# Will this change to a Trainium2 kernel pass its check?

The kernel runs 3 model parts in a row (qformer, siglip, santa) on the 8 cores of one Trainium2 chip. It is written with Tile and Bass and kept as a source tree under src/, which a build step joins into one file. The check builds it, runs it in the instruction-level simulator with the race detector on, and compares the outputs with a reference. The source before the change passes.

## The change

~~~diff
--- a/src/common/carry.py
+++ b/src/common/carry.py
@@ -16,6 +16,8 @@
             base = k.cols(name, at, n)[0:rows, :]
             a = s.dve.did(k.nc.vector.tensor_tensor(self.cols[0:rows, first : first + n], ps[0:rows, first : first + n], base, ALU.add))
         return a
+    def wide(self, n, width):
+        return self.cols[:, 0:n].unsqueeze(2).broadcast_to([128, n, width])
     def col(self, i, lo=0, hi=128):
         return self.cols[lo:hi, i : i + 1]
 
--- a/src/common/ffn.py
+++ b/src/common/ffn.py
@@ -6,10 +6,11 @@
     nc, pe, act = k.nc, s.pe, s.act
     ps = [k.arena.bank(banks[m])[0:n, 0:256] for m, n in enumerate(blocks)]
     marks = []
-    for part, (lo, hi) in enumerate(spans(x.cuts)):
+    for lo, hi in spans(x.cuts):
+        last = hi == x.cuts[-1]
         for m, n in enumerate(blocks):
-            ins = chain(nc, ps[m], [(w[:, j, 128 * m : 128 * m + n], x.block(j)) for j in range(lo, hi)], start=not part, stop=bool(part))
-            if part:
+            ins = chain(nc, ps[m], [(w[:, j, 128 * m : 128 * m + n], x.block(j)) for j in range(lo, hi)], start=lo == 0, stop=last)
+            if last:
                 a = pe.did(ins)
                 act.wait(a)
                 marks.append(act.did(nc.scalar.activation(hid[0:n, m, :], ps[m], ACT.Gelu_apprx_tanh, bias=bias(m))))
--- a/src/common/halves.py
+++ b/src/common/halves.py
@@ -7,7 +7,7 @@
         self.give = give or [put(f"{name}_give{i}", [128, hi - lo, width], BF) for i, (lo, hi) in enumerate(spans(cuts))]
         self.all = [put(f"{name}_all{i}", [128, 8, (hi - lo) * width], BF) for i, (lo, hi) in enumerate(spans(cuts))]
     def names(self):
-        return [f"{self.name}_{i}" for i in range(2)]
+        return [f"{self.name}_{i}" for i in range(len(self.all))]
     def part(self, j):
         return int(j >= self.cuts[1])
     def block(self, j):
--- a/src/common/setup.py
+++ b/src/common/setup.py
@@ -18,6 +18,9 @@
             sem = take()
             act.dma_start(out=view, in_=source).then_inc(sem, 16)
             s.counted(sem, 16, t)
+    k.act_pid = act.partition_id()
+    for t, view, source in qformer_load.value_weights(k, p):
+        k.stream.load(t, (view, source), queue=act)
     with Section(k, "setup") as s:
         k.pid = sp.partition_id()
         for i, (t, view, source) in enumerate(qformer_load.own_weights(k, p)):
@@ -32,9 +35,9 @@
         act.preload_act_table_set("natural_log_exp_and_others")
         c.fill(k, s)
         heads.zeros(k, s, p)
-        s.pool.settle()
-        s.pool.did(nc.gpsimd.memset(k.stack4.raw[:], 0.0))
-    k.act_pid = act.partition_id()
+        for stack in (k.stack3, k.stack4):
+            s.pool.settle()
+            s.pool.did(nc.gpsimd.memset(stack.raw[:], 0.0))
     qformer_load.memory(k, p, k.stream)
     qformer_load.norm_vectors(k, k.stack2)
     more_vectors(k, "vectors2", act, k.stack2)
--- a/src/common/vectors.py
+++ b/src/common/vectors.py
@@ -14,6 +14,11 @@
         assert self.used <= self.rows, name
         out = self.raw[r0 : r0 + step * (rows - 1) + 1 : step, start : start + width]
         self.parts.append((out, src.rearrange("(r w) -> r w", w=width)))
+    def reserve(self, name, n):
+        self.at[name] = (self.used, n)
+        self.used += n
+        assert self.used <= self.rows, name
+        return self.raw[self.used - n : self.used, :]
     def turn(self, k, s, bank):
         ps = k.arena.bank(bank, BF)[:, 0 : self.rows]
         a = s.pe.did(k.nc.tensor.transpose(ps, self.raw[:], k.consts.ident[0 : self.rows, 0 : self.rows]))
--- a/src/main.py
+++ b/src/main.py
@@ -4,7 +4,7 @@
     cols, rows, vec = (None, ALL), (ALL, None), (ALL,)
     spec = {"qformer_w_up": cols, "qformer_b_up": vec, "qformer_w_down": rows}
     pairs = ("core_a", "core_b")
-    spec |= {"qformer_mem": ("hbm", None), "qformer_w_ck": (None, pairs), "qformer_w_cv": (None, pairs), "qformer_b_ck": (pairs,), "qformer_b_cv": (pairs,)}
+    spec |= {"qformer_mem": ("hbm", None), "qformer_w_ck": (None, pairs), "qformer_w_cv": (None, pairs), "qformer_b_ck": (pairs,)}
     for n in ("q", "k", "v"):
         spec |= {"siglip_w_" + n: cols, "siglip_b_" + n: vec}
     past = (ALL, None, None, None)
--- a/src/qformer/layer.py
+++ b/src/qformer/layer.py
@@ -12,18 +12,19 @@
         inputs.turn_x(k, s, p)
     with Section(k, "q_self") as s:
         work = self_attention.project(k, s, p)
-        self_attention.run(k, s, p, work)
+        self_attention.run(k, s, p, work, lambda s: memory.turn(k, s, p, range(0, 1)))
     k.x.scatter("mix0", p.mix_got[0][:], p.mix_give[:])
 def first_out(k, p):
     with Section(k, "q_keys") as s:
-        memory.turn(k, s, p)
+        turned = memory.turn(k, s, p, range(1, 6))
         inputs.turn_own(k, s, p, 3, k.stack2.turn(k, s, 4))
-        memory.keys(k, s, p, 0, 4)
+        memory.keys(k, s, p, 0, 2, turned)
+        s.pe.wait(*turned.values())
     with Section(k, "q_out0") as s:
         ps, a = project(k, s, lambda c: p.w_o[:, c, :], lambda c: p.mix_got[0][:, c, :], 8, 6, 0)
         marks = []
-        fill = [lambda s: memory.keys(k, s, p, 4, 6), lambda s: memory.keys(k, s, p, 6, 8)]
-        fill += [lambda s: marks.append(memory.keys(k, s, p, 8, 11)), lambda s: memory.keys_out(k, s, p, 1, marks[0])]
+        fill = [lambda s: memory.keys(k, s, p, 2, 4), lambda s: memory.keys(k, s, p, 4, 7)]
+        fill += [lambda s: marks.append(memory.keys(k, s, p, 7, 11)), lambda s: memory.keys_out(k, s, p, 1, marks[0])]
         residual.close(k, s, p, ps, (a,), ("q_g_a", "q_b_a", None), fill)
         memory.keys_out(k, s, p, 0, marks[0])
     p.x[0].send(k)
@@ -34,8 +35,7 @@
         for give in p.v_give:
             s.hand(give, (s.act, s.act.n), (s.dve, s.dve.n))
         cross_attention.queries(k, s, p)
-        s.dve.wait(k.stack3.turn(k, s, 1))
-        s.dve.did(k.nc.vector.tensor_tensor(p.xb[:], p.xb[:], k.wide("q_b_co", 32), ALU.add))
+        k.stack3.turn(k, s, 0)
         warm(k, 6)
     k.x.within_pair("v", p.v, p.v_give)
 def cross_half(k, p):
@@ -43,13 +43,16 @@
         s.act.touch(k.attn.pT, k.attn.recip)
         s.dve.touch(k.attn.diag, k.attn.maxes, p.mix_give)
         cross_attention.run(k, s, p)
-        warm(k, 12)
+        warm(k, 7)
     k.x.scatter("mix1", p.mix_got[1][:], p.mix_give[:])
 def second_out(k, p):
     with Section(k, "q_out1") as s:
+        s.dve.wait(p.b_co.make(k, s, lambda c, j: p.w_co[:, c, 128 * j : 128 * j + 128], 8, "q_b_cv", [(0, 6, 128, "q_b_co", 0)], 3))
+        s.dve.did(k.nc.vector.tensor_tensor(p.xb[:], p.xb[:], p.b_co.wide(6, 32), ALU.add))
+        s.dve.settle()
         ps, a = project(k, s, lambda c: p.w_co[:, c, :], lambda c: p.mix_got[1][:, c, :], 8, 6, 0)
         residual.close(k, s, p, ps, (a,), ("q_g_c", "q_b_c", "q_b_down"), [lambda s: warm(k, 2), lambda s: warm(k, 3)])
-        p.b_up.make(k, s, lambda j, m: p.w_up[:, j, 128 * m : 128 * m + 128], 6, "q_b_c", [(0, 3, 128, "q_b_up", 0)], 3)
+        p.b_up.make(k, s, lambda j, m: p.w_up[:, j, 128 * m : 128 * m + 128], 6, "q_b_c", [(0, 3, 128, "q_b_up", 0)], 4)
         warm(k, 18)
         k.nc.scalar.preload_act_table_set("gelu_apprx_tanh_and_others")
     p.x[1].send(k)
--- a/src/qformer/load.py
+++ b/src/qformer/load.py
@@ -22,10 +22,15 @@
     for n in ("b_co", "g_c", "b_c", "b_down", "g_m", "b_m"):
         stack.add("q_" + n, k.ins["qformer_" + n][:], 6)
     stack.add("q_b_up", k.ins["qformer_b_up"][:], 3)
+    rows, src = stack.reserve("q_b_cv", 8), k.ins["qformer_b_cv"].rearrange("(i c) -> i c", c=192)
+    stack.parts += [(rows[0::2, :], src[:, 0:128]), (rows[1::2, 64:128], src[:, 128:192])]
+    return stack.parts
 def own_weights(k, p):
     own = own_columns(k.pid)
-    parts = [(t, t[:], blocks(k, n)[:, :, own]) for n, t in (("w_k", p.w_k), ("w_q", p.w_q), ("w_v", p.w_v))]
-    return [*parts, (p.row_v, p.row_v[:], k.ins["qformer_b_v"][own].unsqueeze(0))]
+    return [(t, t[:], blocks(k, n)[:, :, own]) for n, t in (("w_k", p.w_k), ("w_q", p.w_q))]
+def value_weights(k, p):
+    own = own_columns(k.act_pid)
+    return [(p.w_v, p.w_v[:], blocks(k, "w_v")[:, :, own]), (p.row_v, p.row_v[:], k.ins["qformer_b_v"][own].unsqueeze(0))]
 def memory(k, p, st):
     src = k.ins["qformer_mem"].rearrange("(t p) f -> p t f", p=128)
     for t, cols in zip(p.mem_nat, (slice(0, 768), slice(768, 1408))):
@@ -37,7 +42,6 @@
     out_weights(k, "w_o", p.w_o, st)
 def cross(k, p, st):
     st.load(p.w_cv, (p.w_cv[:], blocks(k, "w_cv")))
-    st.load(p.row_cv, (p.row_cv[:], k.ins["qformer_b_cv"][:].unsqueeze(0)))
     st.load(p.w_cq, (p.w_cq[:], blocks(k, "w_cq")[:, :, own_columns(k.pid)]))
 def out_weights(k, name, t, st):
     src = k.ins["qformer_" + name].rearrange("(j r) c -> r j c", r=192)
--- a/src/qformer/memory.py
+++ b/src/qformer/memory.py
@@ -4,24 +4,26 @@
 from src.qformer.plan import KEYS, TURN, VALUES
 ALU = mybir.AluOpType
 ACT = mybir.ActivationFunctionType
-def turn(k, s, p):
-    freed = []
-    for g, lo in enumerate(range(0, 11, 2)):
-        hi = min(lo + 2, 11)
+def turn(k, s, p, groups):
+    freed = {}
+    for g in groups:
+        lo, hi = 2 * g, min(2 * g + 2, 11)
         nat, first = (p.mem_nat[0], 0) if hi <= 6 else (p.mem_nat[1], 6)
-        if g >= len(TURN):
+        if g - len(TURN) in freed:
             s.pe.wait(freed[g - len(TURN)])
         views = [nat[:, t, 128 * (j - first) : 128 * (j - first) + 128] for j in range(lo, hi) for t in range(4)]
         ps, ins = turn_blocks(k, views, TURN[g % len(TURN)], 128)
         a = s.pe.did(ins)
-        line, copy = (s.dve, k.nc.vector.tensor_copy) if g % 2 else (s.act, k.nc.scalar.copy)
+        line, copy = (s.act, k.nc.scalar.copy) if g in (1, 3) else (s.dve, k.nc.vector.tensor_copy)
         line.wait(a)
-        freed.append(line.did(copy(p.memT[:, lo:hi, :].rearrange("p j (t r) -> p (j t) r", r=128), ps)))
-    s.pe.wait(*freed[-2:])
-    for bank, mark in zip(TURN, [*freed[4:6], *freed[2:4]]):
-        s.hand(bank, mark)
-def keys(k, s, p, lo, hi):
+        freed[g] = line.did(copy(p.memT[:, lo:hi, :].rearrange("p j (t r) -> p (j t) r", r=128), ps))
+        if g + len(TURN) not in groups:
+            s.hand(TURN[g % len(TURN)], freed[g])
+    return freed
+def keys(k, s, p, lo, hi, turned={}):
     for j in range(lo, hi):
+        if j % 2 == 0 and j // 2 in turned:
+            s.pe.wait(turned[j // 2])
         for h in range(2):
             ins = k.nc.tensor.matmul(k.arena.bank(KEYS[h]), lhsT=p.w_ck[:, j, 64 * h : 64 * h + 128], rhs=p.memT[:, j, :], start=j == 0, stop=j == 10)
     return s.pe.did(ins)
@@ -41,8 +43,7 @@
         ps = k.arena.bank(bank)[:, 0:384].rearrange("p (t c) -> p t c", c=192)
         for t in range(2):
             at = 128 * (2 * b + t)
-            chain(nc, ps[:, t, :], [(p.memT[:, j, at : at + 128], p.w_cv[:, j, :]) for j in range(11)], stop=False)
-            ins = nc.tensor.matmul(ps[:, t, :], lhsT=k.consts.ones[0:1, :], rhs=p.row_cv[:], start=False, stop=True)
+            ins = chain(nc, ps[:, t, :], [(p.memT[:, j, at : at + 128], p.w_cv[:, j, :]) for j in range(11)])
         a = s.pe.did(ins)
         line, copy = (s.dve, nc.vector.tensor_copy) if b else (s.act, nc.scalar.copy)
         line.wait(a)
--- a/src/qformer/plan.py
+++ b/src/qformer/plan.py
@@ -4,9 +4,9 @@
 from src.common.halves import Gathered, Scattered
 SELF = Rings(rows=(0, 1), shifted=(2, 3), sums=(5,), outputs=(4,))
 CROSS = Rings(rows=(0, 1), shifted=(2, 3), sums=(5,), outputs=(4, 6))
-TURN = (6, 7, 0, 1)
-KEYS, VALUES = (6, 5), (0, 4)
-CUTS = (0, 3, 6)
+TURN = (7, 0, 1, 2)
+KEYS, VALUES = (6, 5), (4, 1)
+CUTS = (0, 6)
 class Plan:
     def __init__(self, m):
         p = m.early.put
@@ -25,9 +25,9 @@
         self.w_up = p("w_up", [128, 6, 384], BF)
         self.w_down = p("w_down", [128, 3, 768], BF)
         self.xT = p("xT", [128, 6, 256], BF)
-        self.row_v, self.row_cv = p("q_row_v", [1, 128], BF), p("q_row_cv", [1, 192], BF)
+        self.row_v = p("q_row_v", [1, 128], BF)
         self.masked_bias = p("masked_bias", [128, 2], F32)
-        self.b_cq, self.b_up = Carried(p, "c_b_cq", 1), Carried(p, "c_b_up", 3)
+        self.b_cq, self.b_up, self.b_co = Carried(p, "c_b_cq", 1), Carried(p, "c_b_up", 3), Carried(p, "c_b_co", 6)
         self.qz = p("qz", [128, 3, 128], BF)
         self.kT = p("kT", [128, 2, 512], BF)
         self.v = p("v", [128, 2, 4 * 128], BF)
--- a/src/qformer/self_attention.py
+++ b/src/qformer/self_attention.py
@@ -29,12 +29,13 @@
             act.wait(m)
             made.append(act.did(nc.scalar.copy(p.v_self[:], vps)))
     return keys, units, values, made
-def run(k, s, p, work):
+def run(k, s, p, work, beside):
     keys, units, values, made = work
     values(0)
     units = [(p.qz[:, u, :], p.kT_self[:], [keys, *units[u]]) for u in range(3)]
     groups = heads.whole(lambda t: p.v_self[:, t, :])
-    fill = [lambda s: None, lambda s: values(1)]
+    nothing = lambda s: None
+    fill = [nothing, lambda s: values(1), nothing, nothing, beside]
     a = attend(k, s, units, 2, (groups, made), SCALE, SELF, k.attn.views(3, 2), heads.finish(k, s, p), fill)
     s.hand(p.mix_give, a)
 
--- a/src/schedule.py
+++ b/src/schedule.py
@@ -38,7 +38,7 @@
         put = m.kept.put
         self.sems = {n: tc.alloc_semaphore("line_" + n) for n in ("pe", "act", "dve", "pool")}
         self.consts, self.norm, self.attn = Consts(self, put), Norm(put), Scratch(put)
-        self.stack, self.stack2, self.stack3, self.stack4 = (Stack(put, f"stack{i}", n) for i, n in enumerate((3, 21, 39, 100)))
+        self.stack, self.stack2, self.stack3, self.stack4 = (Stack(put, f"stack{i}", n) for i, n in enumerate((3, 21, 47, 100)))
         columns = Columns(self.stack, self.stack2, self.stack3, self.stack4)
         self.col, self.wide, self.cols, self.col16 = columns.col, columns.wide, columns.cols, columns.col16
         self.stream, self.warm = Stream(self), Warm(put, BF)
@@ -73,7 +73,7 @@
         more_vectors(k, "vectors3", k.nc.sync, k.stack3)
         qformer.first_out(k, p)
         qformer.cross_queries(k, p)
-        st.after(p.x[0].all[1])
+        st.after(p.x[0].all[-1])
         qformer_load.late(k, p, st)
         qformer_load.ffn_weights(k, p, st)
         qformer.cross_half(k, p)
@@ -82,7 +82,7 @@
         siglip_load.out_rest(k, st)
         santa_load.loads(k, t, st, ("w_k",))
         qformer.second_out(k, p)
-        st.after(p.x[1].all[1])
+        st.after(p.x[1].all[-1])
         siglip_load.loads(k, s, st)
         siglip_load.up_rest(k, s, st)
         qformer.ffn(k, p)
~~~

## Review

The change moves several loads, bank tables and fills across files of src/. Which engines and semaphores carry the early loads, and what stands around the moved act.partition_id and the new value_weights loads?

~~~text
$ cat -n src/common/setup.py | sed -n '1,46p'
1	from src.common.lines import Section
2	from src.qformer import heads
3	from src.qformer import load as qformer_load
4	def setup(k, p):
5	    nc, c, act, sp, take = k.nc, k.consts, k.nc.scalar, k.nc.sync, k.stream.take
6	    eye, half = c.tables(nc)
7	    with Section(k, "tokens") as s:
8	        sem = take()
9	        act.dma_start(out=c.id32[:], in_=eye[:, :]).then_inc(sem, 16)
10	        s.counted(sem, 16, c.id32)
11	        a = s.dve.did(nc.vector.memset(c.ones[:], 1.0))
12	        b = s.dve.did(nc.vector.memset(k.warm.source[:], 1.0))
13	        s.hand(c.ones, a)
14	        s.hand(k.warm.source, b)
15	        nc.vector.wait_ge(sem, 16)
16	        s.dve.did(nc.vector.tensor_copy(c.ident[:], c.id32[:]))
17	        for t, (view, source) in zip(p.x_nat, qformer_load.tokens(k, p)):
18	            sem = take()
19	            act.dma_start(out=view, in_=source).then_inc(sem, 16)
20	            s.counted(sem, 16, t)
21	    with Section(k, "setup") as s:
22	        k.pid = sp.partition_id()
23	        for i, (t, view, source) in enumerate(qformer_load.own_weights(k, p)):
24	            sem = take()
25	            sp.dma_start(out=view, in_=source).then_inc(sem, 16)
26	            s.counted(sem, 16, t)
27	            if i == 1:
28	                sem = take()
29	                for view, source in qformer_load.own_vectors(k, p, k.stack, half):
30	                    sp.dma_start(out=view, in_=source).then_inc(sem, 16)
31	                s.counted(sem, 16 * len(k.stack.parts), k.stack.raw)
32	        act.preload_act_table_set("natural_log_exp_and_others")
33	        c.fill(k, s)
34	        heads.zeros(k, s, p)
35	        s.pool.settle()
36	        s.pool.did(nc.gpsimd.memset(k.stack4.raw[:], 0.0))
37	    k.act_pid = act.partition_id()
38	    qformer_load.memory(k, p, k.stream)
39	    qformer_load.norm_vectors(k, k.stack2)
40	    more_vectors(k, "vectors2", act, k.stack2)
41	def more_vectors(k, name, queue, stack, extra=()):
42	    parts, sem = [*stack.parts, *[x for _, *xs in extra for x in xs]], k.stream.take()
43	    with Section(k, name) as s:
44	        for view, source in parts:
45	            queue.dma_start(out=view, in_=source).then_inc(sem, 16)
46	        s.counted(sem, 16 * len(parts), stack.raw, *[t for t, *_ in extra])
~~~

setup.py imports Section from src/common/lines.py. What do did, wait, settle, hand, touch and counted do, and what ends a Section?

~~~text
$ cat -n src/common/lines.py | sed -n '1,49p'
1	import re
2	class Line:
3	    def __init__(self, engine, sem):
4	        self.engine, self.sem, self.n = engine, sem, 0
5	    def did(self, ins):
6	        ins.then_inc(self.sem, 1)
7	        self.n += 1
8	        return self, self.n
9	    def wait(self, *marks):
10	        for line, n in marks:
11	            self.engine.wait_ge(line.sem, n)
12	    def touch(self, *places):
13	        for place in places:
14	            first = [slice(0, 1)] * (len(place.shape) - 1) + [slice(0, 2)]
15	            self.did(self.engine.memzero(place[tuple(first)]))
16	        self.settle()
17	    def settle(self):
18	        if self.n:
19	            self.engine.wait_ge(self.sem, self.n)
20	class Section:
21	    def __init__(self, k, name):
22	        self.k, self.name, self.done, self.handed = k, name, {}, set()
23	        nc = k.nc
24	        engines = {"pe": nc.tensor, "act": nc.scalar, "dve": nc.vector, "pool": nc.gpsimd}
25	        self.pe, self.act, self.dve, self.pool = (Line(e, k.sems[n]) for n, e in engines.items())
26	        self.lines = self.pe, self.act, self.dve, self.pool
27	    def hand(self, tensor, *marks):
28	        tensor = self.k.arena.psum[tensor] if isinstance(tensor, int) else tensor
29	        for line, n in marks:
30	            self.done.setdefault((line.sem, n), []).append(tensor[:])
31	        self.handed.add(tensor.name)
32	    def counted(self, sem, total, *tensors):
33	        self.done[(sem, total)] = [t[:] for t in tensors]
34	        self.handed.update(t.name for t in tensors)
35	    def __enter__(self):
36	        self.guard = self.k.tc.tile_critical(name=self.name, done=self.done)
37	        self.guard.__enter__()
38	        return self
39	    def __exit__(self, kind, value, trace):
40	        if kind is None:
41	            tensors = self.k.arena.tensors
42	            for line in self.lines:
43	                if not line.n:
44	                    continue
45	                body = " ".join(str(i) for i in self.k.nc.cur_bb.bb.instructions if str(i.engine) == str(line.engine.engine))
46	                named = dict.fromkeys(re.findall(r"sym_ap\(([^)]*)\)", body))
47	                rest = [tensors[n][:] for n in named if n in tensors and n not in self.handed]
48	                self.done.setdefault((line.sem, line.n), []).extend(rest)
49	        return self.guard.__exit__(kind, value, trace)
~~~

How does a Stack keep its parts and its row count, and how does turn spread them to columns?

~~~text
$ cat -n src/common/vectors.py | sed -n '1,39p'
1	from src.common.arena import BF, F32
2	class Stack:
3	    def __init__(self, put, name, rows, dtype=BF):
4	        self.rows, self.used, self.at, self.parts = rows, 0, {}, []
5	        self.raw = put(name + "_raw", [rows, 128], dtype)
6	        self.cols, self.cols16 = put(name + "_cols", [128, rows], F32), put(name + "_cols16", [128, rows], BF)
7	    def add(self, name, src, rows, width=128, start=0, spread=None):
8	        if name not in self.at:
9	            n = 4 if spread else rows
10	            self.at[name] = (self.used, n)
11	            self.used += n
12	        first, step = spread or (0, 1)
13	        r0 = self.at[name][0] + first
14	        assert self.used <= self.rows, name
15	        out = self.raw[r0 : r0 + step * (rows - 1) + 1 : step, start : start + width]
16	        self.parts.append((out, src.rearrange("(r w) -> r w", w=width)))
17	    def turn(self, k, s, bank):
18	        ps = k.arena.bank(bank, BF)[:, 0 : self.rows]
19	        a = s.pe.did(k.nc.tensor.transpose(ps, self.raw[:], k.consts.ident[0 : self.rows, 0 : self.rows]))
20	        s.dve.wait(a)
21	        s.dve.did(k.nc.vector.tensor_copy(self.cols16[:], ps))
22	        return s.dve.did(k.nc.vector.tensor_copy(self.cols[:], ps))
23	class Columns:
24	    def __init__(self, *stacks):
25	        self.stacks = stacks
26	    def find(self, name):
27	        return next((st.cols, *st.at[name]) for st in self.stacks if name in st.at)
28	    def cols(self, name, at, n):
29	        cols, c, _ = self.find(name)
30	        return cols[:, c + at : c + at + n]
31	    def col16(self, name, i):
32	        return next(st.cols16[:, st.at[name][0] + i : st.at[name][0] + i + 1] for st in self.stacks if name in st.at)
33	    def col(self, name, i=0, parts=128, start=0):
34	        cols, c, _ = self.find(name)
35	        return cols[start : start + parts, c + i : c + i + 1]
36	    def wide(self, name, width, lo=0, hi=None):
37	        cols, c, rows = self.find(name)
38	        hi = rows if hi is None else hi
39	        return cols[:, c + lo : c + hi].unsqueeze(2).broadcast_to([128, hi - lo, width])
~~~

vectors.py shows that turn transposes all of raw, so the half rows of q_b_cv need the stack3 memset. How do the loads lay out w_co, w_cv and the stack3 rows?

~~~text
$ cat -n src/qformer/load.py | sed -n '1,49p'
1	from concourse import bass
2	def own_columns(pid):
3	    return bass.ds(pid // 2 * 192 + pid % 2 * 64, 128)
4	def blocks(k, name):
5	    return k.ins["qformer_" + name].rearrange("(j p) c -> p j c", p=128)
6	def tokens(k, p):
7	    return [(t[:], k.ins["qformer_x"][lo:hi, :]) for t, (lo, hi) in zip(p.x_nat, ((0, 96), (96, 176), (176, 256)))]
8	def own_vectors(k, p, stack, half):
9	    own = own_columns(k.pid)
10	    for name in ("b_k", "b_q"):
11	        stack.add("q_" + name, k.ins["qformer_" + name][own], 1)
12	    stack.add("mask", half[k.pid, :], 1)
13	    return stack.parts
14	def norm_vectors(k, stack):
15	    for n in ("b_o", "g_a", "b_a"):
16	        stack.add("q_" + n, k.ins["qformer_" + n][:], 6)
17	    for h in range(2):
18	        stack.add(f"q_b_ck{h}", k.ins["qformer_b_ck"][64 * h : 64 * h + 128], 1)
19	    stack.add("q_b_cq", k.ins["qformer_b_cq"][own_columns(k.act_pid)], 1)
20	    return stack.parts
21	def later_vectors(k, stack):
22	    for n in ("b_co", "g_c", "b_c", "b_down", "g_m", "b_m"):
23	        stack.add("q_" + n, k.ins["qformer_" + n][:], 6)
24	    stack.add("q_b_up", k.ins["qformer_b_up"][:], 3)
25	def own_weights(k, p):
26	    own = own_columns(k.pid)
27	    parts = [(t, t[:], blocks(k, n)[:, :, own]) for n, t in (("w_k", p.w_k), ("w_q", p.w_q), ("w_v", p.w_v))]
28	    return [*parts, (p.row_v, p.row_v[:], k.ins["qformer_b_v"][own].unsqueeze(0))]
29	def memory(k, p, st):
30	    src = k.ins["qformer_mem"].rearrange("(t p) f -> p t f", p=128)
31	    for t, cols in zip(p.mem_nat, (slice(0, 768), slice(768, 1408))):
32	        st.load(t, (t[:], src[:, :, cols]), queue=k.nc.scalar)
33	def first(k, p, st):
34	    x = k.ins["qformer_x"]
35	    st.load(p.w_ck, (p.w_ck[:], blocks(k, "w_ck")))
36	    st.load(p.x_own, (p.x_own[0:12, :], x[bass.ds(k.pid * 12, 12), :]), (p.x_own[12:32, :], x[bass.ds(k.pid * 20 + 96, 20), :]))
37	    out_weights(k, "w_o", p.w_o, st)
38	def cross(k, p, st):
39	    st.load(p.w_cv, (p.w_cv[:], blocks(k, "w_cv")))
40	    st.load(p.row_cv, (p.row_cv[:], k.ins["qformer_b_cv"][:].unsqueeze(0)))
41	    st.load(p.w_cq, (p.w_cq[:], blocks(k, "w_cq")[:, :, own_columns(k.pid)]))
42	def out_weights(k, name, t, st):
43	    src = k.ins["qformer_" + name].rearrange("(j r) c -> r j c", r=192)
44	    st.load(t, *[(t[:, e::2, :], src[64 * e : 64 * e + 128, :, :]) for e in range(2)])
45	def late(k, p, st):
46	    out_weights(k, "w_co", p.w_co, st)
47	def ffn_weights(k, p, st):
48	    st.load(p.w_up, (p.w_up[:], blocks(k, "w_up")))
49	    st.load(p.w_down, (p.w_down[:], blocks(k, "w_down")))
~~~

Which banks and semaphore marks does the old layer.py use in each section that the change edits?

~~~text
$ cat -n src/qformer/layer.py | sed -n '1,71p'
1	from concourse import mybir
2	from src.common.ffn import down, up
3	from src.common.lines import Section
4	from src.common.out_proj import project
5	from src.common.warm import warm
6	from src.qformer import cross_attention, inputs, memory, residual, self_attention
7	from src.qformer.config import FF_BLOCKS
8	ALU = mybir.AluOpType
9	def self_half(k, p):
10	    with Section(k, "q_in") as s:
11	        warm(k, 5)
12	        inputs.turn_x(k, s, p)
13	    with Section(k, "q_self") as s:
14	        work = self_attention.project(k, s, p)
15	        self_attention.run(k, s, p, work)
16	    k.x.scatter("mix0", p.mix_got[0][:], p.mix_give[:])
17	def first_out(k, p):
18	    with Section(k, "q_keys") as s:
19	        memory.turn(k, s, p)
20	        inputs.turn_own(k, s, p, 3, k.stack2.turn(k, s, 4))
21	        memory.keys(k, s, p, 0, 4)
22	    with Section(k, "q_out0") as s:
23	        ps, a = project(k, s, lambda c: p.w_o[:, c, :], lambda c: p.mix_got[0][:, c, :], 8, 6, 0)
24	        marks = []
25	        fill = [lambda s: memory.keys(k, s, p, 4, 6), lambda s: memory.keys(k, s, p, 6, 8)]
26	        fill += [lambda s: marks.append(memory.keys(k, s, p, 8, 11)), lambda s: memory.keys_out(k, s, p, 1, marks[0])]
27	        residual.close(k, s, p, ps, (a,), ("q_g_a", "q_b_a", None), fill)
28	        memory.keys_out(k, s, p, 0, marks[0])
29	    p.x[0].send(k)
30	    k.x.within_pair("k", p.kT, p.k_give)
31	def cross_queries(k, p):
32	    with Section(k, "q_cross_q") as s:
33	        memory.values(k, s, p)
34	        for give in p.v_give:
35	            s.hand(give, (s.act, s.act.n), (s.dve, s.dve.n))
36	        cross_attention.queries(k, s, p)
37	        s.dve.wait(k.stack3.turn(k, s, 1))
38	        s.dve.did(k.nc.vector.tensor_tensor(p.xb[:], p.xb[:], k.wide("q_b_co", 32), ALU.add))
39	        warm(k, 6)
40	    k.x.within_pair("v", p.v, p.v_give)
41	def cross_half(k, p):
42	    with Section(k, "q_cross") as s:
43	        s.act.touch(k.attn.pT, k.attn.recip)
44	        s.dve.touch(k.attn.diag, k.attn.maxes, p.mix_give)
45	        cross_attention.run(k, s, p)
46	        warm(k, 12)
47	    k.x.scatter("mix1", p.mix_got[1][:], p.mix_give[:])
48	def second_out(k, p):
49	    with Section(k, "q_out1") as s:
50	        ps, a = project(k, s, lambda c: p.w_co[:, c, :], lambda c: p.mix_got[1][:, c, :], 8, 6, 0)
51	        residual.close(k, s, p, ps, (a,), ("q_g_c", "q_b_c", "q_b_down"), [lambda s: warm(k, 2), lambda s: warm(k, 3)])
52	        p.b_up.make(k, s, lambda j, m: p.w_up[:, j, 128 * m : 128 * m + 128], 6, "q_b_c", [(0, 3, 128, "q_b_up", 0)], 3)
53	        warm(k, 18)
54	        k.nc.scalar.preload_act_table_set("gelu_apprx_tanh_and_others")
55	    p.x[1].send(k)
56	def ffn(k, p):
57	    with Section(k, "q_ffn") as s:
58	        marks = up(k, s, p.w_up, p.x[1], FF_BLOCKS, p.b_up.col, p.hid, (0, 1, 2))
59	        k.stack4.turn(k, s, 5)
60	        down(k, s, p.w_down, p.hid, marks, p.y, 0, FF_BLOCKS, (3, 4))
61	    p.y.send(k, 0)
62	    with Section(k, "q_down") as s:
63	        down(k, s, p.w_down, p.hid, [], p.y, 1, FF_BLOCKS, (6,))
64	        k.nc.scalar.preload_act_table_set("natural_log_exp_and_others")
65	        warm(k, 16)
66	    p.y.send(k, 1)
67	def close(k, s, p):
68	    s.dve.touch(k.norm.near, p.r, p.y0T)
69	    ps, a = p.y.fold(k, s, 0)
70	    fill = [lambda s: warm(k, 2), lambda s: warm(k, 3), lambda s: warm(k, 4)]
71	    return residual.close(k, s, p, ps, (a,), ("q_g_m", "q_b_m", None), fill, end=True)
~~~

lines.py showed that hand publishes a tensor or bank at the marks it is given, and that other tensors are published at the final count of each line whose instructions name them. What does memory.py do with TURN, KEYS and VALUES?

~~~text
$ cat -n src/qformer/memory.py | sed -n '1,52p'
1	from concourse import mybir
2	from src.common.matmul import chain
3	from src.common.turn import turn_blocks
4	from src.qformer.plan import KEYS, TURN, VALUES
5	ALU = mybir.AluOpType
6	ACT = mybir.ActivationFunctionType
7	def turn(k, s, p):
8	    freed = []
9	    for g, lo in enumerate(range(0, 11, 2)):
10	        hi = min(lo + 2, 11)
11	        nat, first = (p.mem_nat[0], 0) if hi <= 6 else (p.mem_nat[1], 6)
12	        if g >= len(TURN):
13	            s.pe.wait(freed[g - len(TURN)])
14	        views = [nat[:, t, 128 * (j - first) : 128 * (j - first) + 128] for j in range(lo, hi) for t in range(4)]
15	        ps, ins = turn_blocks(k, views, TURN[g % len(TURN)], 128)
16	        a = s.pe.did(ins)
17	        line, copy = (s.dve, k.nc.vector.tensor_copy) if g % 2 else (s.act, k.nc.scalar.copy)
18	        line.wait(a)
19	        freed.append(line.did(copy(p.memT[:, lo:hi, :].rearrange("p j (t r) -> p (j t) r", r=128), ps)))
20	    s.pe.wait(*freed[-2:])
21	    for bank, mark in zip(TURN, [*freed[4:6], *freed[2:4]]):
22	        s.hand(bank, mark)
23	def keys(k, s, p, lo, hi):
24	    for j in range(lo, hi):
25	        for h in range(2):
26	            ins = k.nc.tensor.matmul(k.arena.bank(KEYS[h]), lhsT=p.w_ck[:, j, 64 * h : 64 * h + 128], rhs=p.memT[:, j, :], start=j == 0, stop=j == 10)
27	    return s.pe.did(ins)
28	def keys_out(k, s, p, h, ready):
29	    ps, bias, give = k.arena.bank(KEYS[h]), k.col(f"q_b_ck{h}"), p.k_give[h]
30	    line = (s.act, s.dve)[h]
31	    line.wait(ready)
32	    if h:
33	        a = line.did(k.nc.vector.tensor_scalar(give[:], ps, bias, None, ALU.add))
34	    else:
35	        a = line.did(k.nc.scalar.activation(give[:], ps, ACT.Identity, bias=bias))
36	    s.hand(KEYS[h], a)
37	    s.hand(give, a)
38	def values(k, s, p):
39	    nc = k.nc
40	    for b, bank in enumerate(VALUES):
41	        ps = k.arena.bank(bank)[:, 0:384].rearrange("p (t c) -> p t c", c=192)
42	        for t in range(2):
43	            at = 128 * (2 * b + t)
44	            chain(nc, ps[:, t, :], [(p.memT[:, j, at : at + 128], p.w_cv[:, j, :]) for j in range(11)], stop=False)
45	            ins = nc.tensor.matmul(ps[:, t, :], lhsT=k.consts.ones[0:1, :], rhs=p.row_cv[:], start=False, stop=True)
46	        a = s.pe.did(ins)
47	        line, copy = (s.dve, nc.vector.tensor_copy) if b else (s.act, nc.scalar.copy)
48	        line.wait(a)
49	        for h in range(2):
50	            out = p.v_give[h][:, 256 * b : 256 * b + 256].rearrange("p (t c) -> p t c", c=128)
51	            a = line.did(copy(out, ps[:, :, 64 * h : 64 * h + 128]))
52	        s.hand(bank, a)
~~~

vectors.py showed the stack columns. Which regions hold the tiles of the qformer plan, and where do the Carried tiles and CUTS sit there?

~~~text
$ cat -n src/qformer/plan.py | sed -n '1,46p'
1	from src.common.arena import BF, F32
2	from src.common.attend import Rings
3	from src.common.carry import Carried
4	from src.common.halves import Gathered, Scattered
5	SELF = Rings(rows=(0, 1), shifted=(2, 3), sums=(5,), outputs=(4,))
6	CROSS = Rings(rows=(0, 1), shifted=(2, 3), sums=(5,), outputs=(4, 6))
7	TURN = (6, 7, 0, 1)
8	KEYS, VALUES = (6, 5), (0, 4)
9	CUTS = (0, 3, 6)
10	class Plan:
11	    def __init__(self, m):
12	        p = m.early.put
13	        self.w_q, self.w_k, self.w_v, self.w_cq = (p(n, [128, 6, 128], BF) for n in ("w_q", "w_k", "w_v", "w_cq"))
14	        self.x_nat = [p("x_nat0", [96, 768], BF), p("x_nat1", [80, 768], BF), p("x_nat2", [80, 768], BF)]
15	        self.x_own = p("x_own", [32, 768], BF)
16	        self.mem_nat = [p("mem_nat0", [128, 4, 768], BF), p("mem_nat1", [128, 4, 640], BF)]
17	        self.w_ck, self.w_cv = (p(n, [128, 11, 192], BF) for n in ("w_ck", "w_cv"))
18	        self.memT = p("memT", [128, 11, 512], BF)
19	        p = m.outs.put
20	        self.w_o, self.w_co = (p(n, [128, 8, 768], BF) for n in ("w_o", "w_co"))
21	        p = m.kept.put
22	        self.y0T = p("y0T", [128, 6, 32], BF)
23	        self.y0 = p("y0", [32, 768], BF)
24	        p = m.work.put
25	        self.w_up = p("w_up", [128, 6, 384], BF)
26	        self.w_down = p("w_down", [128, 3, 768], BF)
27	        self.xT = p("xT", [128, 6, 256], BF)
28	        self.row_v, self.row_cv = p("q_row_v", [1, 128], BF), p("q_row_cv", [1, 192], BF)
29	        self.masked_bias = p("masked_bias", [128, 2], F32)
30	        self.b_cq, self.b_up = Carried(p, "c_b_cq", 1), Carried(p, "c_b_up", 3)
31	        self.qz = p("qz", [128, 3, 128], BF)
32	        self.kT = p("kT", [128, 2, 512], BF)
33	        self.v = p("v", [128, 2, 4 * 128], BF)
34	        self.kT_self = p("kT_self", [128, 256], BF)
35	        self.v_self = p("v_self", [128, 2, 128], BF)
36	        self.k_give, self.v_give = ([p(f"{n}_give{h}", [128, 512], BF) for h in range(2)] for n in "kv")
37	        self.mix_give = p("mix_give", [128, 8, 32], BF)
38	        self.mix_got = [p(f"mix_got{n}", [128, 8, 32], BF) for n in (0, 1)]
39	        self.xb = p("xb", [128, 6, 32], F32)
40	        self.r = p("r", [128, 6, 32], F32)
41	        x0 = Gathered(p, "x0", CUTS, 32)
42	        self.x = [x0, Gathered(p, "x1", CUTS, 32, x0.give)]
43	        self.hid = p("hid", [128, 3, 256], BF)
44	        self.y = Scattered(p, "y", (0, 4, 6))
45	    def shared(self):
46	        return [self.kT, self.v, *self.mix_got, *self.x[0].all, *self.x[1].all, *self.y.got]
~~~

The diff adds a Carried b_co with the full range of 128 rows. What does make compute, on which bank, and with which waits?

~~~text
$ cat -n src/common/carry.py | sed -n '1,20p'
1	from concourse import mybir
2	from src.common.arena import F32
3	from src.common.matmul import chain
4	ALU = mybir.AluOpType
5	class Carried:
6	    def __init__(self, put, name, n):
7	        self.cols = put(name, [128, n], F32)
8	    def make(self, k, s, w, nb, norm_bias, parts, bank):
9	        ps = k.arena.bank(bank)
10	        for first, n, rows, _, _ in parts:
11	            for i in range(first, first + n):
12	                ins = chain(k.nc, ps[0:rows, i : i + 1], [(w(j, i), k.col16(norm_bias, j)) for j in range(nb)])
13	        a = s.pe.did(ins)
14	        s.dve.wait(a)
15	        for first, n, rows, name, at in parts:
16	            base = k.cols(name, at, n)[0:rows, :]
17	            a = s.dve.did(k.nc.vector.tensor_tensor(self.cols[0:rows, first : first + n], ps[0:rows, first : first + n], base, ALU.add))
18	        return a
19	    def col(self, i, lo=0, hi=128):
20	        return self.cols[lo:hi, i : i + 1]
~~~

The diff calls names() over len(self.all) but leaves part and block. Do part, block and send stay in range when cuts is (0, 6)?

~~~text
$ cat -n src/common/halves.py | sed -n '1,35p'
1	from src.common.arena import BF
2	def spans(cuts):
3	    return list(zip(cuts, cuts[1:]))
4	class Gathered:
5	    def __init__(self, put, name, cuts, width, give=None):
6	        self.name, self.cuts, self.width = name, cuts, width
7	        self.give = give or [put(f"{name}_give{i}", [128, hi - lo, width], BF) for i, (lo, hi) in enumerate(spans(cuts))]
8	        self.all = [put(f"{name}_all{i}", [128, 8, (hi - lo) * width], BF) for i, (lo, hi) in enumerate(spans(cuts))]
9	    def names(self):
10	        return [f"{self.name}_{i}" for i in range(2)]
11	    def part(self, j):
12	        return int(j >= self.cuts[1])
13	    def block(self, j):
14	        i = self.part(j)
15	        return self.all[i][:].rearrange("p c (j t) -> p c j t", t=self.width)[:, :, j - self.cuts[i], :]
16	    def own(self, j):
17	        i = self.part(j)
18	        return self.give[i][:, j - self.cuts[i], :]
19	    def send(self, k):
20	        for n, got, given in zip(self.names(), self.all, self.give):
21	            k.x.gather(n, got[:], given[:].rearrange("p j t -> p (j t)"))
22	class Scattered:
23	    def __init__(self, put, name, cuts):
24	        self.name, self.cuts = name, cuts
25	        self.give, self.got = ([put(f"{name}_{n}{i}", [128, 8, 32 * (hi - lo)], BF) for i, (lo, hi) in enumerate(spans(cuts))] for n in ("give", "got"))
26	    def names(self):
27	        return [f"{self.name}_{i}" for i in range(2)]
28	    def send(self, k, i):
29	        k.x.scatter(self.names()[i], self.got[i][:], self.give[i][:])
30	    def fold(self, k, s, bank):
31	        ps = k.arena.bank(bank)[:, 0 : 32 * self.cuts[-1]]
32	        for (lo, hi), got in zip(spans(self.cuts), self.got):
33	            for c in range(8):
34	                ins = k.nc.tensor.matmul(ps[:, 32 * lo : 32 * hi], lhsT=k.consts.ident[:], rhs=got[:, c, :], start=c == 0, stop=c == 7)
35	        return ps.rearrange("p (j t) -> p j t", t=32), s.pe.did(ins)
~~~

part stays 0 for (0, 6). The self-attention fill now holds a memory turn. Which banks do project and run use, and which marks does the section pass on?

~~~text
$ cat -n src/qformer/self_attention.py | sed -n '1,39p'
1	from concourse import mybir
2	from src.common.attend import attend
3	from src.common.matmul import chain
4	from src.qformer import heads
5	from src.qformer.config import SCALE
6	from src.qformer.plan import SELF
7	ALU = mybir.AluOpType
8	ACT = mybir.ActivationFunctionType
9	def project(k, s, p):
10	    nc, a, pe, act, ones = k.nc, k.arena, s.pe, s.act, k.consts.ones
11	    kps, qps = a.bank(3)[:, 0:256], a.bank(4)[:, 0:256]
12	    vps = a.bank(5)[:, 0:256].rearrange("p (t c) -> p t c", c=128)
13	    m = pe.did(chain(nc, kps, [(p.w_k[:, j, :], p.xT[:, j, :]) for j in range(6)]))
14	    n = pe.did(chain(nc, qps, [(p.w_q[:, j, :], p.xT[:, j, :]) for j in range(6)]))
15	    turned = k.stack.turn(k, s, 6)
16	    s.hand(6, turned)
17	    for line in (act, s.dve, s.pool):
18	        line.wait(turned)
19	    act.wait(m)
20	    keys = act.did(nc.scalar.activation(p.kT_self[:], kps, ACT.Identity, bias=k.col("q_b_k")))
21	    act.wait(heads.mask_bias(k, s, p, k.col("q_b_q"), 0))
22	    m = n
23	    units = heads.queries(k, s, p, qps, m, lambda lo, hi: k.col("q_b_q", parts=hi - lo, start=lo), 0)
24	    made = []
25	    def values(t):
26	        chain(nc, vps[:, t, :], [(p.xT[:, j, 128 * t : 128 * t + 128], p.w_v[:, j, :]) for j in range(6)], stop=False)
27	        m = pe.did(nc.tensor.matmul(vps[:, t, :], lhsT=ones[0:1, :], rhs=p.row_v[:], start=False, stop=True))
28	        if t:
29	            act.wait(m)
30	            made.append(act.did(nc.scalar.copy(p.v_self[:], vps)))
31	    return keys, units, values, made
32	def run(k, s, p, work):
33	    keys, units, values, made = work
34	    values(0)
35	    units = [(p.qz[:, u, :], p.kT_self[:], [keys, *units[u]]) for u in range(3)]
36	    groups = heads.whole(lambda t: p.v_self[:, t, :])
37	    fill = [lambda s: None, lambda s: values(1)]
38	    a = attend(k, s, units, 2, (groups, made), SCALE, SELF, k.attn.views(3, 2), heads.finish(k, s, p), fill)
39	    s.hand(p.mix_give, a)
~~~

Hazards so far: bank order for TURN and VALUES, fill placement, and odd half rows of b_cv. self_attention.run passes the new fill list of five entries to attend. After which engine work of steps 0 to 4 does the fill run?

~~~text
$ cat -n src/common/attend.py | sed -n '76,102p'
76	    n, lead = len(units), 1 if len(rings.rows) == 2 else 2
77	    for step in range(n + lead + 1):
78	        if step < n:
79	            maxima(step)
80	        if fill:
81	            fill.pop(0)(s)
82	        if 0 <= step - lead < n:
83	            weights(step - lead)
84	        if 0 <= step - lead - 1:
85	            weigh(step - lead - 1)
86	    last = [(rings.rows, read[-1]), (rings.shifted, exped[-1]), (rings.sums, summed[-1]), (rings.outputs, freed[-1])]
87	    for banks, mark in last:
88	        for bank in banks:
89	            if bank != BANK:
90	                s.hand(bank, mark)
91	    s.hand(k.attn.pT, (pe, pe.n))
92	    for t in (k.attn.diag, k.attn.maxes, k.attn.recip):
93	        s.hand(t, freed[-1])
94	    return freed[-1]
95	class Scratch:
96	    def __init__(self, put):
97	        self.diag, self.pT = put("a_diag", [128, 4, 128], BF), put("a_pT", [128, 24, 128], BF)
98	        self.maxes, self.recip = put("a_maxes", [128, 8], F32), put("a_recip", [128, 512], F32)
99	        self.tensors = [self.diag, self.pT, self.maxes, self.recip]
100	    def views(self, units, tiles):
101	        weights = self.pT[:, 0 : units * tiles, :].rearrange("p (u t) q -> p u t q", t=tiles)
102	        return self.diag, weights, self.maxes, self.recip
~~~

q_self runs five steps, so the fifth fill runs before weigh(2). layer.py showed queries after values in q_cross_q. Which banks does cross_attention.queries use while stack3.turn now takes bank 0?

~~~text
$ cat -n src/qformer/cross_attention.py | sed -n '1,18p'
1	from src.common.attend import attend
2	from src.common.matmul import chain
3	from src.qformer import heads
4	from src.qformer.config import SCALE
5	from src.qformer.plan import CROSS
6	def queries(k, s, p):
7	    a = p.b_cq.make(k, s, lambda j, i: p.w_cq[:, j, :], 6, "q_b_a", [(0, 1, 128, "q_b_cq", 0)], 2)
8	    for line in (s.dve, s.act, s.pool):
9	        line.wait(a)
10	    s.act.wait(heads.mask_bias(k, s, p, p.b_cq.col(0), 1))
11	    ps = k.arena.bank(3)[:, 0:256]
12	    a = s.pe.did(chain(k.nc, ps, [(p.w_cq[:, j, :], p.x[0].block(j)) for j in range(6)]))
13	    heads.queries(k, s, p, ps, a, lambda lo, hi: p.b_cq.col(0, lo, hi), 1)
14	def run(k, s, p):
15	    kT, v = (t[:].rearrange("p e r -> p (e r)") for t in (p.kT, p.v))
16	    units = [(p.qz[:, u, :], kT, []) for u in range(3)]
17	    a = attend(k, s, units, 8, (heads.whole(lambda t: v[:, 128 * t : 128 * t + 128]), []), SCALE, CROSS, k.attn.views(3, 8), heads.finish(k, s, p))
18	    s.hand(p.mix_give, a)
~~~

The banks of values, make, queries and stack3.turn in q_cross_q read as 4, 1, 2, 3, 0, all apart. main.py gives b_cv an entry before the change, and none after. What does the check print for the changed kernel?

## Verdict

1. The change moves w_v loads to the scalar queue, turns memory group 0 inside q_self, sends x in one part and folds b_cv through w_co into xb.
2. Banks: group 0 takes bank 7, outside SELF. Groups 1 to 5 take 0, 1, 2, 7, 0; group 5 waits for freed[1], and banks are handed at their last copy. q_cross_q's values, queries and turn use 4, 1, 2, 3, 0.
3. memT: keys 0 and 1 read group 0, published at the DVE end of q_self. The later groups are waited for in q_keys.
4. Fill order: the fifth fill runs at step 4 before weigh(2); PE and DVE take both in the same order, so no cycle shows.
5. Parts: part stays 0 for (0, 6).
6. Memory: stack3 needs 36 + 3 + 8 = 47 rows.
7. Values, the weightiest risk: only the upper half of odd b_cv rows is loaded, the rest is zero by memset, and w_co repeats rows 64 to 128, so each bias row counts once. Softmax weights sum to one. xb settles before the residual.

Forecast: passes.

## The check

~~~text
tile_stack_qformer_siglip_santa.py: 45 modules, 1580 lines
Relative error of output 0 in the simulator: 3.471e-03
Relative error of output 1 in the simulator: 4.517e-03
Relative error of output 2 in the simulator: 5.254e-03
1 passed
~~~

## What the pass rests on

The check passed with relative errors from 3.471e-03 to 5.254e-03, so the changed kernel holds. Item 7 of the verdict rested on the memset of stack3.raw in setup. What does the check print when that memset alone is left out and the one of stack4 stays?

The memset of stack3.raw in setup.py guards the left halves of the four odd q_b_cv rows, rows 40, 42, 44 and 46. The load fills only columns 64 to 128 of those rows, while stack3.turn in q_cross_q transposes all 47 rows and Carried.make then uses the columns against w_co, whose repeated rows need zeros there. Without the memset these bytes are unwritten when the PE reads them, so the read should be reported as uninitialized.

~~~diff
--- a/src/common/setup.py
+++ b/src/common/setup.py
@@ -35,7 +35,7 @@
         act.preload_act_table_set("natural_log_exp_and_others")
         c.fill(k, s)
         heads.zeros(k, s, p)
-        for stack in (k.stack3, k.stack4):
+        for stack in (k.stack4,):
             s.pool.settle()
             s.pool.did(nc.gpsimd.memset(stack.raw[:], 0.0))
     qformer_load.memory(k, p, k.stream)
~~~

The build should succeed; the run should stop in the simulator at the PE transpose of stack3_raw in q_cross_q with a message that the read finds uninitialized bytes, likely on several workers. No race or deadlock should be reported.

~~~text
tile_stack_qformer_siglip_santa.py: 45 modules, 1580 lines
E   concourse.bass_interp.WorkerFailure: Worker process crashed during simulation: 2 (exit code 1), 4 (exit code 1), 7 (exit code 1), 8 (exit code 1)
E   Worker 2 raised bass_rust.NonfiniteError: bank0 has 256 nan elements, 4.25531914893617%
E   caused by RuntimeError: in instruction I-1052: OpDebugInfo(OpDebugInfoData { op_name: None, tensorizer_id: None, filename: Some("tile_stack_qformer_siglip_santa.py"), lineno: Some(566), bass_funcname: Some("common_vectors__Stack.turn"), kernel_name: Some("test_tile_stack_qformer_siglip_santa:timed_kernel"), 
E   (The other workers' errors are in this exception's `raised`, and on stderr.)
1 failed
~~~

## Why

The changed kernel passed. In src/qformer/load.py the q_b_cv loads write eight new rows of stack3.raw, but in rows 40, 42, 44 and 46 only columns 64 to 127. The memset in src/common/setup.py supplies zeros for the other halves. With that memset alone left out, the run failed in Stack.turn: worker 2 reported 256 NaN elements in bank0, as many as four half rows of 64 hold. The runs do not isolate the other edits, such as the bank tables, the single x part or the early turn of group 0.

The verdict held; the forecast for the run without the memset named an uninitialized read, but the error was NonfiniteError.

Stack.turn transposes all of raw: where the kernel passed, loads or a memset had written every byte of stack3.raw before that, and where it failed, four half rows had neither.

Read before the verdict: src/common/setup.py:1-46, src/common/lines.py:1-49, src/common/vectors.py:1-39, src/qformer/load.py:1-49, src/qformer/layer.py:1-71, src/qformer/memory.py:1-52, src/qformer/plan.py:1-46, src/common/carry.py:1-20, src/common/halves.py:1-35, src/qformer/self_attention.py:1-39, src/common/attend.py:76-102, src/qformer/cross_attention.py:1-18.
